# Will this change to a Trainium2 kernel pass its check?

The kernel runs 3 model parts in a row (tinystar, lstm, stablelm) on the 8 cores of one Trainium2 chip. It is written with Tile and Bass and kept as a source tree under src/, which a build step joins into one file. The check builds it, runs it in the instruction-level simulator with the race detector on, and compares the outputs with a reference. The source before the change passes.

## The change

~~~diff
--- a/src/common/plan.py
+++ b/src/common/plan.py
@@ -55,7 +55,9 @@
     ("step", 3456),
     ("y1_mine", 2048),
     ("y1", 4096),
-    ("outputs", 12288),
+    ("y0", 1536),
+    ("values", 8192),
+    ("y1_spare", 2560),
     ("sx", 2048),
     ("query_blocks", 2048),
     ("v_new", 512),
@@ -63,7 +65,6 @@
     ("top", 256),
     ("spread_max", 512),
 ])
-_share("y0", "sx")
 _share("x_raw", "query_blocks")
 _share("y2_mine", "v_new")
 _share("smix", "spread_max")
@@ -89,9 +90,11 @@
     ("y2", 4096),
 ], _gap + 20480)
 def values_spot(group):
-    if group < 6:
-        return "ring", 4096 * group if group < 4 else LATE_WEIGHTS["sq"] + 4096 * (group - 4)
-    return "keys", 4096 * (group - 6)
+    if group < 2:
+        return "values", 4096 * group
+    if group < 4:
+        return "ring", LATE_WEIGHTS["sq"] + 4096 * (group - 2)
+    return ("ring", 4096 * (group - 4)) if group < 8 else ("keys", 4096 * (group - 8))
 BANKS = {
     "wide": (0, 2, 2),
     "queries": (0, 1, 2),
--- a/src/loads.py
+++ b/src/loads.py
@@ -15,9 +15,9 @@
         Gate("kv0"), o0, *up0[:2], *keys[0:2], *up0[2:], down0[0], keys[2], down0[1], kv1, keys[3], down0[2], keys[4],
         down0[3], q1, keys[5], o1, keys[6], *up1[:2],
         Gate("kv1"), *keys[7:9], *up1[2:], *keys[9:11], *down1[:2], keys[11], down1[2], *keys[12:16], down1[3],
-        w_in, w_back, lstm_o, so, sq,
-        Gate("xt"), sk,
-        Gate("state0"), sv,
-        Gate("state1"), *values,
+        w_in, w_back, lstm_o,
+        Gate("xt"), sq,
+        Gate("state0"), sk,
+        Gate("state1"), sv, so, *values,
     ]
 
--- a/src/lstm/state.py
+++ b/src/lstm/state.py
@@ -4,10 +4,10 @@
 def load_state(core, ins):
     arena, nc = core.arena, core.nc
     h0 = arena.tile("h0", [SEQS, WIDTH], BF16, name="h0")
-    nc.sync.dma_start(out=h0[:], in_=ins["lstm_h0"][:, :].rearrange("(j c) n -> c j n", c=8))
+    nc.gpsimd.dma_start(out=h0[:], in_=ins["lstm_h0"][:, :].rearrange("(j c) n -> c j n", c=8))
     c0 = arena.tile("c0", [SEQS, P], BF16, name="c0")
     mine = ins["lstm_c0"][:, :].rearrange("(j c) (b u) -> b c j u", c=8, u=P)[bass.ds(core.pid, 1)].squeeze(0)
-    nc.sync.dma_start(out=c0[:], in_=mine)
+    nc.gpsimd.dma_start(out=c0[:], in_=mine)
     return h0, c0
 def turn_state(core, h0, c0):
     arena, nc, eye = core.arena, core.nc, core.consts.eye
--- a/src/schedule.py
+++ b/src/schedule.py
@@ -28,9 +28,9 @@
         core.consts.load("step", "spread", "split")
         late = []
         def load_rest():
-            core.stable_gains = Columns(core, "stable_gains", 8, stablelm_weights.column_vectors(ins), core.nc.sync)
+            core.stable_gains = Columns(core, "stable_gains", 8, stablelm_weights.column_vectors(ins), core.nc.gpsimd)
             rows = lstm_weights.row_vectors(ins, core.pid) + stablelm_weights.row_vectors(ins)
-            core.rows_late = Rows(core, "rows_late", rows, core.nc.sync)
+            core.rows_late = Rows(core, "rows_late", rows, core.nc.gpsimd)
             late.extend([lstm_state.load_state(core, ins), stablelm_weights.load_angles(core, ins)])
         keys = Keys(core, "turn_keys")
         x, (xt, handover_exchange) = tinystar.run(core, x, load_rest, keys.turn_groups)
@@ -43,9 +43,10 @@
         sent = []
         def between(t, rows):
             if t == 2:
-                sent.append(handover.send_output(core, y0))
                 core.spare.add(stablelm.task(core, keys, angles, rows[0], rows[1], outs[2]))
             core.spare.fill(BUDGET[t])
+            if t == 2:
+                sent.append(handover.send_output(core, y0))
             if t == 4:
                 handover.store_output(core, sent[0], outs[0])
         lstm.run(core, loaded, xt, outs[1], between)
--- a/src/stablelm/weights.py
+++ b/src/stablelm/weights.py
@@ -15,7 +15,7 @@
 def load_angles(core, ins):
     raw = core.arena.tile("angles", [P, 2, ROTARY], BF16, name="angles_raw")
     for i, name in enumerate(("cos", "sin")):
-        core.nc.sync.dma_start(out=raw[:, i, :], in_=ins[f"stablelm_{name}"][:, :].to_broadcast([P, ROTARY]))
+        core.nc.gpsimd.dma_start(out=raw[:, i, :], in_=ins[f"stablelm_{name}"][:, :].to_broadcast([P, ROTARY]))
     return raw
 def cast_angles(core, raw):
     out = core.arena.tile("angles_cast", [P, 2, ROTARY], F32, name="angles")
--- a/src/tinystar/handover.py
+++ b/src/tinystar/handover.py
@@ -27,10 +27,10 @@
     marks = exchange.send(parts, "R p f -> S p R f")
     core.stream.open("xt", marks[1])
 def send_output(core, y0):
-    rows = core.arena.tile("outputs", [P, 8, WIDTH], BF16, name="y0_all")
-    send_to_first(core, rows[:], lambda rank: rows[:, rank, :], y0[:])
+    rows = core.nc.dram_tensor("y0_first", [8 * P, WIDTH], BF16)
+    slots = rows[:, :].rearrange("(m c) d -> c m d", c=8)
+    send_to_first(core, rows[:, :], lambda rank: slots[rank], y0[:])
     return rows
 def store_output(core, rows, out):
-    target = out[:, :].rearrange("(m c) d -> m (c d)", c=8)
-    store_on_first(core, core.nc.sync, target, rows[:].rearrange("m c d -> m (c d)"))
+    store_on_first(core, core.nc.sync, out[:, :], rows[:, :])
 
~~~

## Review

The diff replaces the outputs region of src/common/plan.py with y0, values and y1_spare and rewrites values_spot. Which offsets, sizes and shared regions does the whole plan file print, and what does LATE_WEIGHTS put into the ring?

~~~text
$ cat -n src/common/plan.py | sed -n '1,80p'
1	SBUF_BYTES = 192 * 1024
2	BANK_BYTES = 2048
3	SLOT = 9216
4	SLOTS = 8
5	SPOTS = {}
6	def _lay(first, table, limit=SBUF_BYTES):
7	    for name, size in table:
8	        assert name not in SPOTS and first % 32 == 0, name
9	        SPOTS[name] = (first, size)
10	        first += size
11	    assert first <= limit, f"{table[-1][0]} ends at {first}, {first - limit} bytes too far"
12	    return first
13	def _share(name, owner):
14	    SPOTS[name] = SPOTS[owner]
15	_ring = _lay(0, [
16	    ("fixed", 32),
17	    ("consts", 2688),
18	    ("gains", 384),
19	    ("stable_gains", 128),
20	    ("angles", 32),
21	    ("rows_late", 2816),
22	    ("small", 1024),
23	    ("state", 3072),
24	    ("cell", 768),
25	    ("state_mine", 384),
26	    ("stable_gains_rows", 2048),
27	    ("h0", 2048),
28	    ("c0", 256),
29	])
30	_keys = _lay(_ring, [("ring", SLOT * SLOTS)])
31	_work = _lay(_keys, [("keys", 65536)])
32	_lay(_work, [
33	    ("kt", 4096),
34	    ("vo", 2048),
35	    ("qt", 3072),
36	    ("x", 3072),
37	    ("xn", 1536),
38	    ("h", 1536),
39	    ("kv_all", 2048),
40	    ("pt", 3072),
41	    ("mix", 1536),
42	    ("mixed", 768),
43	    ("hid", 6144),
44	    ("rows", 9728),
45	    ("wkv", 1536),
46	])
47	_share("const_raw", "hid")
48	_share("kv", "mixed")
49	_share("x_first", "mix")
50	_share("gains_rows", "x")
51	_share("y0t", "hid")
52	_late = _lay(_work, [
53	    ("xt", 9216),
54	    ("x_mine", 1536),
55	    ("step", 3456),
56	    ("y1_mine", 2048),
57	    ("y1", 4096),
58	    ("outputs", 12288),
59	    ("sx", 2048),
60	    ("query_blocks", 2048),
61	    ("v_new", 512),
62	    ("scores", 2048),
63	    ("top", 256),
64	    ("spread_max", 512),
65	])
66	_share("y0", "sx")
67	_share("x_raw", "query_blocks")
68	_share("y2_mine", "v_new")
69	_share("smix", "spread_max")
70	LATE_WEIGHTS = {"sk": 0, "sv": 8192, "w_in": 36864, "w_back": 45056, "lstm_o": 53248, "so": 55296, "sq": 63488}
71	_gap = _ring + 16384
72	_lay(_gap, [
73	    ("sxn", 2048),
74	    ("sh", 4096),
75	    ("qk", 2048),
76	    ("turning", 1024),
77	    ("product", 1024),
78	    ("sq", 512),
79	    ("angles_cast", 64),
80	], _gap + 20480)
~~~

Lines 53 to 60 put the old outputs region 20352 bytes after _work; mix (20480) and hid (22784) of the earlier table lie under its new pieces y0 and values. LATE_WEIGHTS on line 70 gives sq 63488. Which other spots and value places does the rest of the plan file add?

~~~text
$ cat -n src/common/plan.py | sed -n '81,130p'
81	_lay(_gap, [
82	    ("shifted", 2048),
83	    ("weight_blocks", 4096),
84	    ("new_diagonal", 1024),
85	    ("srec", 2048),
86	    ("smix_half", 2048),
87	    ("sx_mine", 512),
88	    ("smix_all", 4096),
89	    ("y2", 4096),
90	], _gap + 20480)
91	def values_spot(group):
92	    if group < 6:
93	        return "ring", 4096 * group if group < 4 else LATE_WEIGHTS["sq"] + 4096 * (group - 4)
94	    return "keys", 4096 * (group - 6)
95	BANKS = {
96	    "wide": (0, 2, 2),
97	    "queries": (0, 1, 2),
98	    "turn_keys": (2, 1, 2),
99	    "narrow": (4, 1, 2),
100	    "total": (6, 1, 2),
101	    "up": (4, 1, 4),
102	    "gates": (0, 1, 4),
103	    "rows": (4, 1, 1),
104	    "late": (5, 1, 2),
105	    "qkv": (5, 2, 1),
106	    "odd": (7, 1, 1),
107	}
~~~

Line 70 places the late weights by name, and the diff's values_spot places the value groups by number. Which lines of src/ use values_spot, the y0, y1 or outputs spots, y1_spare, send_to_first, store_on_first, or open a stream gate?

~~~text
$ grep -rnE 'values_spot|LATE_WEIGHTS|SPOTS|"y0|"y1|outputs"|"sx"|send_to_first|store_on_first|stream\.open|Gate\(|y1_spare|"values"' src
src/tinystar/handover.py:1:from src.common.exchange import Gather, send_to_first, store_on_first
src/tinystar/handover.py:7:    y0 = core.arena.tile("y0", [P, WIDTH], BF16, name="y0")
src/tinystar/handover.py:19:    bank = arena.bank("narrow", [P, KT, TOKENS], BF16, turn=0, name="y0t_bank")
src/tinystar/handover.py:23:        packed = arena.tile("y0t", [P, KT, hi - lo], BF16, at=at, name=f"y0t{i}")
src/tinystar/handover.py:28:    core.stream.open("xt", marks[1])
src/tinystar/handover.py:30:    rows = core.arena.tile("outputs", [P, 8, WIDTH], BF16, name="y0_all")
src/tinystar/handover.py:31:    send_to_first(core, rows[:], lambda rank: rows[:, rank, :], y0[:])
src/tinystar/handover.py:35:    store_on_first(core, core.nc.sync, target, rows[:].rearrange("m c d -> m (c d)"))
src/tinystar/project.py:28:    core.stream.open(f"kv{i}", mark)
src/common/arena.py:1:from src.common.plan import BANKS, BANK_BYTES, SPOTS
src/common/arena.py:9:        first, size = SPOTS[spot]
src/common/plan.py:5:SPOTS = {}
src/common/plan.py:8:        assert name not in SPOTS and first % 32 == 0, name
src/common/plan.py:9:        SPOTS[name] = (first, size)
src/common/plan.py:14:    SPOTS[name] = SPOTS[owner]
src/common/plan.py:51:_share("y0t", "hid")
src/common/plan.py:56:    ("y1_mine", 2048),
src/common/plan.py:57:    ("y1", 4096),
src/common/plan.py:58:    ("outputs", 12288),
src/common/plan.py:59:    ("sx", 2048),
src/common/plan.py:66:_share("y0", "sx")
src/common/plan.py:70:LATE_WEIGHTS = {"sk": 0, "sv": 8192, "w_in": 36864, "w_back": 45056, "lstm_o": 53248, "so": 55296, "sq": 63488}
src/common/plan.py:91:def values_spot(group):
src/common/plan.py:93:        return "ring", 4096 * group if group < 4 else LATE_WEIGHTS["sq"] + 4096 * (group - 4)
src/common/exchange.py:30:def send_to_first(core, out, slot, mine):
src/common/exchange.py:41:def store_on_first(core, engine, out, source):
src/lstm/step.py:53:        self.core.stream.open(f"state{self.t}", mark)
src/lstm/output.py:2:from src.common.exchange import Gather, send_to_first, store_on_first
src/lstm/output.py:22:    bank = core.arena.bank("rows", [SEQS, P], F32, name=f"y1_{t}_bank")
src/lstm/output.py:29:    rows = core.arena.tile("y1", [SEQS, 8, P], BF16, at=2048 * t, name=f"y1_{t}")
src/lstm/output.py:31:    mine = core.arena.tile("y1_mine", [SEQS, P], BF16, at=256 * t, name=f"y1_mine{t}")
src/lstm/output.py:34:    core.stream.open(f"rows{t}", mark)
src/lstm/output.py:40:    rows = core.nc.dram_tensor(f"y1_from{first}", [SEQS * n, 8 * P], BF16)
src/lstm/output.py:42:    send_to_first(core, rows[:, :], lambda rank: slots[rank], mine)
src/lstm/output.py:43:    store_on_first(core, core.nc.sync, out[SEQS * first : SEQS * (first + n), :], rows[:, :])
src/lstm/layer.py:12:    late = core.arena.tile("y1_mine", [SEQS, STEPS - EARLY, P], BF16, at=512, name="y1_mine_late")
src/lstm/weights.py:2:from src.common.plan import LATE_WEIGHTS
src/lstm/weights.py:11:    at = LATE_WEIGHTS
src/loads.py:15:        Gate("kv0"), o0, *up0[:2], *keys[0:2], *up0[2:], down0[0], keys[2], down0[1], kv1, keys[3], down0[2], keys[4],
src/loads.py:17:        Gate("kv1"), *keys[7:9], *up1[2:], *keys[9:11], *down1[:2], keys[11], down1[2], *keys[12:16], down1[3],
(52 lines in all)
~~~

The grep names src/common/exchange.py lines 30 and 41 as the definitions of send_to_first and store_on_first, and src/lstm/output.py lines 40 to 43 as a like use with dram tensors; 12 of the 52 lines of the list are not printed. How do sender, receiver and first core wait in exchange.py?

~~~text
$ cat -n src/common/exchange.py | sed -n '1,60p'
1	from concourse import mybir
2	from concourse.libnrt import ArmIdentity, PhysicalAddress, logical_to_physical_core_id
3	from concourse.replica_groups import get_dma_mask_from_physical
4	from src.common.types import CORES, GROUP
5	class Gather:
6	    def __init__(self, core, outs, stream=None):
7	        self.outs = outs
8	        self.manager = core.tc.collective(replica_groups=GROUP, shared_outs=outs, sems=len(outs), stream=stream)
9	        self.collective = self.manager.__enter__()
10	    def send(self, parts, pattern, sizes=None):
11	        cc, sent = self.collective, []
12	        for recv, out, mine in zip(cc.sems, self.outs, parts):
13	            inc = cc.remote_dma_broadcast_einops(out, mine, remote_sem=recv, repeat=pattern, sizes=sizes)
14	            sent.append((recv, inc, out))
15	        marks = [cc.wait_inc(recv, inc, acquire=[out]) for recv, inc, out in sent]
16	        self.manager.__exit__(None, None, None)
17	        return marks
18	def route_to_first(arm):
19	    rank = arm.logical % CORES
20	    phys = logical_to_physical_core_id(arm.logical - rank, arm.node_id_4)
21	    first = PhysicalAddress.from_phys(phys, arm.node_id_4)
22	    return rank, first.pnc, first.rid, get_dma_mask_from_physical(arm.pa.phys, first.phys)
23	def arriving_on_first():
24	    sums = {}
25	    for k in range(128):
26	        rank, _, _, mask = route_to_first(arm := ArmIdentity(k, n=128))
27	        sums.setdefault(arm.logical - rank, []).append(bin(mask).count("1"))
28	    (total,) = {sum(counts) for counts in sums.values()}
29	    return total
30	def send_to_first(core, out, slot, mine):
31	    tc, ties_none = core.tc, dict(stream="first", alternate_barrier_sems=True)
32	    with tc.collective(replica_groups=GROUP, shared_outs=[out], sems=2, **ties_none) as cc:
33	        recv, sent = cc.sems
34	        for arm in tc.SwitchCoreId([mybir.EngineType.Pool], n=128):
35	            rank, pid, routing_id, mask = route_to_first(arm)
36	            route = dict(pid=pid, routing_id=routing_id, dma_engine_mask=mask)
37	            cc.remote_dma(slot(rank), mine, remote_sem=recv, local_sem=sent, **route)
38	            cc.wait_inc(sent, bin(mask).count("1"), acquire_for_writing=[mine])
39	            if rank == 0:
40	                cc.wait_inc(recv, arriving_on_first(), acquire=[out])
41	def store_on_first(core, engine, out, source):
42	    engine.dma_start(out=out, in_=source, cond=core.pid < 1)
~~~

Line 38 announces sent with mine (here y0) in acquire_for_writing, and line 40 announces recv with out (here the rows) in acquire where rank is 0, by the same code for SBUF and dram. The arena grep line names src/common/arena.py as the user of SPOTS. Does arena.py tie tiles that share bytes to one another, and how?

~~~text
$ cat -n src/common/arena.py | sed -n '1,60p'
1	from src.common.plan import BANKS, BANK_BYTES, SPOTS
2	class Arena:
3	    def __init__(self, stack, tc):
4	        self.tc = tc
5	        self.sbuf = stack.enter_context(tc.sbuf_pool(name="arena", bufs=1))
6	        self.psum = stack.enter_context(tc.psum_pool(name="banks", bufs=1))
7	        self.count = 0
8	    def tile(self, spot, shape, dtype, at=0, name=None):
9	        first, size = SPOTS[spot]
10	        need = _free_bytes(shape, dtype)
11	        assert at + need <= size, f"{spot}: {at} + {need} bytes do not fit in {size}"
12	        self.count += 1
13	        return self.sbuf.tile(shape, dtype, name=name or f"{spot}_{self.count}", offset=first + at)
14	    def bank(self, role, shape, dtype, turn=0, name=None):
15	        first, width, slots = BANKS[role]
16	        assert _free_bytes(shape, dtype) <= width * BANK_BYTES, f"{role}: {shape} does not fit in {width} banks"
17	        self.count += 1
18	        bank = first + width * (turn % slots)
19	        return self.psum.tile(shape, dtype, name=name or f"{role}_{self.count}", offset=bank * BANK_BYTES)
20	def _free_bytes(shape, dtype):
21	    size = 4 if "32" in str(dtype) else 2
22	    for n in shape[1:]:
23	        size *= n
24	    return size
~~~

The diff's loads.py hunk puts late weights and values behind the gates xt, state0 and state1; src/tinystar/handover.py line 28 opens xt, and src/lstm/step.py line 53 opens state{t}. Where in src/ are Gate, the stream class, its queue engine, Keys, values and project reads defined and called?

~~~text
$ grep -rnE 'class |Gate|stream\b|loads\(|values|weights\.sq|weights\.so|spare|BUDGET|dma_start' src
src/tinystar/handover.py:28:    core.stream.open("xt", marks[1])
src/tinystar/layer.py:7:from src.tinystar.project import keys_and_values, normed, queries
src/tinystar/layer.py:12:    core.nc.sync.dma_start(out=raw[:], in_=rows[bass.ds(core.pid, 1), :, :].squeeze(0))
src/tinystar/layer.py:36:        keys_and_values(core, i, h, every, exchange)
src/tinystar/layer.py:41:            core.stream.start("up01")
src/tinystar/project.py:17:def keys_and_values(core, i, h, every, exchange):
src/tinystar/project.py:19:    w = core.stream.get(f"kv{i}")
src/tinystar/project.py:28:    core.stream.open(f"kv{i}", mark)
src/tinystar/project.py:31:    w = core.stream.get(f"q{i}")
src/tinystar/weights.py:1:from src.common.stream import Gate, Load, whole
src/tinystar/weights.py:7:def loads(ins, i):
src/tinystar/attend.py:4:class Attention:
src/tinystar/attend.py:61:    def gather_values(self, b, j):
src/tinystar/attend.py:106:                self.gather_values(b, j)
src/tinystar/residual.py:12:    w = core.stream.get(f"o{i}")
src/tinystar/residual.py:15:def feed_forward(core, i, x, h, spare, times):
src/tinystar/residual.py:21:            w = core.stream.get(f"up{i}{j // KT}")
src/tinystar/residual.py:25:            spare()
src/tinystar/residual.py:29:    weights = [core.stream.get(f"down{i}{j}") for j in range(HIDDEN // WIDTH)]
src/schedule.py:3:from src.common.stream import Stream
src/schedule.py:15:BUDGET = (2.3, 1.2, 5, 6, 6, 6, 6, 6)
src/schedule.py:21:        core.stream = Stream(core, bulk(core, ins))
src/schedule.py:22:        core.stream.start("q0")
src/schedule.py:42:        core.spare.add(keys.task())
src/schedule.py:47:                core.spare.add(stablelm.task(core, keys, angles, rows[0], rows[1], outs[2]))
src/schedule.py:48:            core.spare.fill(BUDGET[t])
src/schedule.py:52:        core.spare.finish()
src/common/arena.py:2:class Arena:
src/common/core.py:5:class Core:
src/common/core.py:10:        self.spare = Background()
src/common/core.py:11:        self.consts = self.stream = None
src/common/stream.py:6:class Load:
src/common/stream.py:9:class Gate:
src/common/stream.py:12:class Stream:
src/common/stream.py:24:            if self.next == len(self.items) or (isinstance(self.items[self.next], Gate) and self.items[self.next].name not in self.marks):
src/common/stream.py:34:        if isinstance(item, Gate):
src/common/stream.py:48:                core.nc.sync.dma_start(out=pick(tile), in_=source, max_dma_last_dim=item.run).then_inc(landed, 16)
src/common/consts.py:7:class Consts:
src/common/consts.py:32:            self.core.nc.scalar.dma_start(out=raw[:], in_=source)
src/common/plan.py:91:def values_spot(group):
(95 lines in all)
~~~

Arena.tile passes shape, dtype, name and an offset (first from SPOTS, plus at) to the pool, so arena.py itself does not tie overlapping tiles together; the grep names src/common/stream.py lines 12 to 48 as the home of the loads. What does a load there wait for before its bytes are written, and on which engine are loads and gates issued?

~~~text
$ cat -n src/common/stream.py | sed -n '1,70p'
1	from src.common.order import SYNC
2	from src.common.plan import SLOT, SLOTS
3	from src.common.types import BF16
4	SEMAPHORES = 12
5	RUN, SHORT_RUN = 1536, 256
6	class Load:
7	    def __init__(self, name, shape, parts, spot=None, at=0, run=RUN):
8	        self.name, self.shape, self.parts, self.spot, self.at, self.run = name, shape, parts, spot, at, run
9	class Gate:
10	    def __init__(self, name):
11	        self.name = name
12	class Stream:
13	    def __init__(self, core, items):
14	        self.core, self.items, self.next, self.slot, self.count = core, list(items), 0, 0, 0
15	        self.landed = [core.tc.alloc_semaphore(f"landed{i}") for i in range(SEMAPHORES)]
16	        self.tiles, self.marks, self.gate = {}, {}, None
17	    def open(self, name, mark):
18	        self.marks[name] = mark
19	    def start(self, name):
20	        while name not in self.tiles:
21	            self._step()
22	    def run_ahead(self, count):
23	        for _ in range(count):
24	            if self.next == len(self.items) or (isinstance(self.items[self.next], Gate) and self.items[self.next].name not in self.marks):
25	                return
26	            self._step()
27	    def get(self, name, ahead=4):
28	        self.start(name)
29	        self.run_ahead(ahead)
30	        return self.tiles[name]
31	    def _step(self):
32	        item, core = self.items[self.next], self.core
33	        self.next += 1
34	        if isinstance(item, Gate):
35	            self.gate = self.marks[item.name]
36	            return
37	        if item.spot is None:
38	            spot, at = "ring", self.slot % SLOTS * SLOT
39	            self.slot += 1
40	        else:
41	            spot, at = item.spot, item.at
42	        tile = core.arena.tile(spot, item.shape, BF16, at=at, name=f"w_{item.name}")
43	        landed = self.landed[self.count % SEMAPHORES]
44	        self.count += 1
45	        done = {(landed, 16 * len(item.parts)): [tile[:]]}
46	        with core.tc.tile_critical(name=f"load_{item.name}", done=done) as section:
47	            for pick, source in item.parts:
48	                core.nc.sync.dma_start(out=pick(tile), in_=source, max_dma_last_dim=item.run).then_inc(landed, 16)
49	        if self.gate is not None:
50	            core.tc.add_manual_dep(section, self.gate.ins.name, SYNC, reason="bulk loads wait for the exchange")
51	        self.tiles[item.name] = tile
52	def whole(tile):
53	    return tile[:]
~~~

The grep pointed to src/tinystar/project.py, where kv gates open and streamed weights are read; rows of stablelm were cut off in that listing. Which lines under src/stablelm get stream weights, make tiles, or make Background steps, and so read sk, sv, so, sq and the values?

~~~text
$ grep -rnE 'stream|tile\(|Load\(|values|yield|^def |    def |arena' src/stablelm
src/stablelm/output.py:6:def own_rows(core, x):
src/stablelm/output.py:7:    own = core.arena.tile("sx_mine", [P, MINE], BF16, name="sx_mine")
src/stablelm/output.py:10:def output(core, own, mix, out):
src/stablelm/output.py:11:    arena, nc = core.arena, core.nc
src/stablelm/output.py:12:    every = arena.tile("smix_all", [P, 8, 2, SEQS], BF16, name="smix_all")
src/stablelm/output.py:15:    w = core.stream.get("so")
src/stablelm/output.py:16:    bank = arena.bank("late", [P, MINE], F32, name="y2_bank")
src/stablelm/output.py:18:    mine = arena.tile("y2_mine", [P, MINE], BF16, name="y2_mine")
src/stablelm/output.py:20:    rows = arena.tile("y2", [P, 8, MINE], BF16, name="y2")
src/stablelm/layer.py:6:def task(core, keys, angles, first, second, out):
src/stablelm/layer.py:7:    arena, nc = core.arena, core.nc
src/stablelm/layer.py:10:    yield 5.0
src/stablelm/layer.py:11:    bank = yield from project.queries_keys_values(core, h)
src/stablelm/layer.py:13:    v_new = arena.tile("v_new", [P, MINE], BF16, name="v_new")
src/stablelm/layer.py:18:    yield 4.0
src/stablelm/layer.py:19:    s = yield from attend.scores(core, keys, queries)
src/stablelm/layer.py:24:    yield 6.0
src/stablelm/layer.py:25:    mix = yield from attend.mixed(core, weights, diagonal, v_new)
src/stablelm/project.py:5:def take_rows(core, first, second):
src/stablelm/project.py:6:    x = core.arena.tile("sx", [P, UNIQUE], BF16, name="sx")
src/stablelm/project.py:10:def normed(core, x):
src/stablelm/project.py:11:    arena, nc = core.arena, core.nc
src/stablelm/project.py:12:    xn = arena.tile("sxn", [P, UNIQUE], BF16, name="sxn")
src/stablelm/project.py:14:    h = arena.tile("sh", [P, 2, BLOCKS, SEQS], BF16, name="sh")
src/stablelm/project.py:16:    banks = [arena.bank("late", [P, BLOCKS // 2, SEQS], BF16, turn=j, name=f"sh_bank{j}") for j in range(2)]
src/stablelm/project.py:29:def queries_keys_values(core, h):
src/stablelm/project.py:30:    bank = core.arena.bank("qkv", [P, 3, MINE], F32, name="sqkv_bank")
src/stablelm/project.py:33:        w = core.stream.get(f"s{name}")
src/stablelm/project.py:36:        yield 2.1
src/stablelm/project.py:38:def rotated(core, bank, angles):
src/stablelm/project.py:39:    arena, nc = core.arena, core.nc
src/stablelm/project.py:40:    qk = arena.tile("qk", [P, 2 * HEADS, HEAD], F32, name="qk")
src/stablelm/project.py:46:    part = lambda i: arena.tile("turning", shape, F32, at=256 * i, name=f"turning{i}")
src/stablelm/project.py:55:def new_scores(core, qk):
src/stablelm/project.py:56:    arena, nc = core.arena, core.nc
src/stablelm/project.py:57:    product = arena.tile("product", [P, HEADS, HEAD], F32, name="product")
src/stablelm/project.py:59:    out = arena.tile("small", [P, HEADS], F32, at=384, name="new_scores")
src/stablelm/project.py:62:def turned_queries(core, qk):
src/stablelm/project.py:63:    arena, nc = core.arena, core.nc
src/stablelm/project.py:64:    out = arena.tile("query_blocks", [P, SEQS, 2, 2, 2], BF16, name="query_blocks")
(102 lines in all)
~~~

Stream lines 22 to 30 answer part: get takes up to ahead further items of the list (4 by default) in its order, and stops early at an unopened gate or at the end of the list; tile sharing in the pool was not shown. In src/stablelm/project.py, which the listing named, are sq, sk and sv read in an order, and with an ahead, that keeps values off unread weights?

~~~text
$ cat -n src/stablelm/project.py | sed -n '1,40p'
1	from src.common.matmul import accumulate
2	from src.common.norm import normalize
3	from src.common.types import ACT, ALU, BF16, F32, P, X
4	from src.stablelm.config import BLOCKS, EPS, HEAD, HEADS, MINE, ROTARY, SEQS, UNIQUE
5	def take_rows(core, first, second):
6	    x = core.arena.tile("sx", [P, UNIQUE], BF16, name="sx")
7	    core.nc.gpsimd.tensor_copy(x[0:96, :], first[:].rearrange("s r u -> s (r u)"))
8	    core.nc.vector.tensor_copy(x[96:P, :], second[0:32, :, :].rearrange("s r u -> s (r u)"))
9	    return x
10	def normed(core, x):
11	    arena, nc = core.arena, core.nc
12	    xn = arena.tile("sxn", [P, UNIQUE], BF16, name="sxn")
13	    normalize(core, xn[:], x[:], UNIQUE, EPS, "s", chunk=512)
14	    h = arena.tile("sh", [P, 2, BLOCKS, SEQS], BF16, name="sh")
15	    view = xn[:].rearrange("t (p k) -> t k p", k=BLOCKS)
16	    banks = [arena.bank("late", [P, BLOCKS // 2, SEQS], BF16, turn=j, name=f"sh_bank{j}") for j in range(2)]
17	    for k in range(BLOCKS):
18	        nc.tensor.transpose(banks[k // 4][:, k % 4, :], view[:, k, :], core.consts.eye[:])
19	    for k in range(BLOCKS // 2):
20	        for a in range(2):
21	            for j in (k, k + 4):
22	                source, out = banks[j // 4][:, j % 4, :], h[:, a, j, :]
23	                gain, bias = core.stable_gains.at("g", a, j), core.stable_gains.at("b", a, j)
24	                if j < 4:
25	                    nc.vector.tensor_scalar(out, source, gain, bias, ALU.mult, ALU.add)
26	                else:
27	                    nc.scalar.activation(out, source, ACT.Identity, bias=bias, scale=gain)
28	    return h
29	def queries_keys_values(core, h):
30	    bank = core.arena.bank("qkv", [P, 3, MINE], F32, name="sqkv_bank")
31	    ones = core.consts.ones[0:1, 0:SEQS]
32	    for i, name in enumerate(("q", "k", "v")):
33	        w = core.stream.get(f"s{name}")
34	        pairs = [(h[:, a, k, :], w[:, BLOCKS * a + k, :]) for a in range(2) for k in range(BLOCKS)]
35	        accumulate(core.nc, bank[:, i, :], pairs + [(ones, core.rows_late.at(f"s_b_{name}", 0, MINE))])
36	        yield 2.1
37	    return bank
38	def rotated(core, bank, angles):
39	    arena, nc = core.arena, core.nc
40	    qk = arena.tile("qk", [P, 2 * HEADS, HEAD], F32, name="qk")
~~~

Lines 32 to 36 show q, then k, then v, each through get with the default ahead of 4, so from the get of sq on the place of the stream pointer decides whether a value load is issued over an unread sk or sv. Which calls in src/ advance the stream, in which files, and how are the value loads built?

~~~text
$ grep -rnE 'stream\.(get|start|run_ahead|open)|ahead=|run_ahead|values|Load\(|spare\.(add|fill|finish)|between\(' src
src/tinystar/handover.py:28:    core.stream.open("xt", marks[1])
src/tinystar/layer.py:7:from src.tinystar.project import keys_and_values, normed, queries
src/tinystar/layer.py:36:        keys_and_values(core, i, h, every, exchange)
src/tinystar/layer.py:41:            core.stream.start("up01")
src/tinystar/project.py:17:def keys_and_values(core, i, h, every, exchange):
src/tinystar/project.py:19:    w = core.stream.get(f"kv{i}")
src/tinystar/project.py:28:    core.stream.open(f"kv{i}", mark)
src/tinystar/project.py:31:    w = core.stream.get(f"q{i}")
src/tinystar/weights.py:9:    kv = Load(f"kv{i}", [P, KT, 2 * HEAD], [
src/tinystar/weights.py:13:    q = Load(f"q{i}", [P, KT, WIDTH], [(whole, spread(w["q"]))])
src/tinystar/weights.py:14:    o = Load(f"o{i}", [P, KT, WIDTH], [(whole, w["o"].rearrange("(k p) n -> p k n", p=P))])
src/tinystar/weights.py:18:        ups.append(Load(f"up{i}{j}", [P, KT, WIDTH], [(whole, spread(w["up"][:, cut]))]))
src/tinystar/weights.py:19:        downs.append(Load(f"down{i}{j}", [P, KT, WIDTH], [(whole, spread(w["down"][cut, :]))]))
src/tinystar/attend.py:61:    def gather_values(self, b, j):
src/tinystar/attend.py:106:                self.gather_values(b, j)
src/tinystar/residual.py:12:    w = core.stream.get(f"o{i}")
src/tinystar/residual.py:21:            w = core.stream.get(f"up{i}{j // KT}")
src/tinystar/residual.py:29:    weights = [core.stream.get(f"down{i}{j}") for j in range(HIDDEN // WIDTH)]
src/schedule.py:22:        core.stream.start("q0")
src/schedule.py:42:        core.spare.add(keys.task())
src/schedule.py:44:        def between(t, rows):
src/schedule.py:47:                core.spare.add(stablelm.task(core, keys, angles, rows[0], rows[1], outs[2]))
src/schedule.py:48:            core.spare.fill(BUDGET[t])
src/schedule.py:52:        core.spare.finish()
src/common/stream.py:22:    def run_ahead(self, count):
src/common/stream.py:27:    def get(self, name, ahead=4):
src/common/stream.py:29:        self.run_ahead(ahead)
src/common/plan.py:91:def values_spot(group):
src/common/exchange.py:28:    (total,) = {sum(counts) for counts in sums.values()}
src/lstm/step.py:53:        self.core.stream.open(f"state{self.t}", mark)
src/lstm/output.py:34:    core.stream.open(f"rows{t}", mark)
src/lstm/layer.py:10:    w_in, w_back, w_o = stream.get("w_in"), stream.get("w_back"), stream.get("lstm_o")
src/lstm/layer.py:29:        between(t, early)
src/lstm/weights.py:13:        Load("w_in", [P, KT, 4, P], gate_blocks(ins["lstm_w_in"], pid), "ring", at["w_in"]),
src/lstm/weights.py:14:        Load("w_back", [P, KT, 4, P], gate_blocks(ins["lstm_w_back"], pid), "ring", at["w_back"]),
src/lstm/weights.py:15:        Load("lstm_o", [P, KT, P], [(whole, ins["lstm_w_o"][:, :].rearrange("(k p) n -> p k n", p=P))], "ring", at["lstm_o"]),
src/build.py:68:        self.imports = list(dict.fromkeys([m for m, _, _ in self.names.values()] + list(self.modules.values())))
src/build.py:170:    for m in LOADED.values():
src/loads.py:8:    values = [cache.value_load(ins, g) for g in range(16)]
src/loads.py:21:        Gate("state1"), *values,
(51 lines in all)
~~~

Lines listed: src/lstm/layer.py line 10 gets w_in, w_back and lstm_o, and src/loads.py line 8 builds 16 values through cache.value_load; the stablelm lines were cut off. In src/stablelm, which lines get keys, so and values, with what ahead, and do the value loads take values_spot in group order?

~~~text
$ grep -rnE 'values_spot|value_load|Load\(|stream|at\[|LATE_WEIGHTS|f"v|sync|gpsimd|range\(16\)' src/stablelm
src/stablelm/output.py:8:    core.nc.sync.dma_start(out=own[:], in_=x[:, bass.ds((core.pid % 4) * MINE, MINE)])
src/stablelm/output.py:15:    w = core.stream.get("so")
src/stablelm/output.py:22:    store_on_first(core, nc.sync, out[:, :], rows[:].rearrange("b r f -> b (r f)"))
src/stablelm/project.py:7:    core.nc.gpsimd.tensor_copy(x[0:96, :], first[:].rearrange("s r u -> s (r u)"))
src/stablelm/project.py:33:        w = core.stream.get(f"s{name}")
src/stablelm/project.py:65:    nc.gpsimd.memset(out[:], 0.0)
src/stablelm/weights.py:1:from src.common.plan import LATE_WEIGHTS
src/stablelm/weights.py:2:from src.common.stream import SHORT_RUN, Load, whole
src/stablelm/weights.py:8:    out = [Load(f"s{k}", [P, KT, MINE], halves(k), "ring", LATE_WEIGHTS[f"s{k}"], SHORT_RUN) for k in ("q", "k", "v")]
src/stablelm/weights.py:10:    return out + [Load("so", [P, KT, MINE], [(whole, o)], "ring", LATE_WEIGHTS["so"])]
src/stablelm/weights.py:18:        core.nc.sync.dma_start(out=raw[:, i, :], in_=ins[f"stablelm_{name}"][:, :].to_broadcast([P, ROTARY]))
src/stablelm/cache.py:1:from src.common.plan import values_spot
src/stablelm/cache.py:2:from src.common.stream import Load
src/stablelm/cache.py:11:    return Load(f"keys{g}", [P, GROUP_SEQS, 2, P], [(flat, group(ins["stablelm_k_past"], g))], "keys", 4096 * g)
src/stablelm/cache.py:12:def value_load(ins, g):
src/stablelm/cache.py:13:    return Load(f"values{g}", [P, GROUP_SEQS, 2, P], [(flat, group(ins["stablelm_v_past"], g))], *values_spot(g))
src/stablelm/cache.py:19:        tile = core.stream.get(f"keys{g}", ahead=1)
src/stablelm/attend.py:43:    core.nc.gpsimd.memset(out[:], 0.0)
src/stablelm/attend.py:79:            tile = core.stream.get(f"values{b // GROUP_SEQS}", ahead=1)
~~~

The grep answers: keys and values are got with ahead=1, s weights and so with 4, and src/stablelm/cache.py line 13 takes values_spot in group order. The diff moves loads, two of them sliced by core.pid, from sync to gpsimd. Where is pid made, and which engines already use it or Rows and Columns?

~~~text
$ grep -rnE 'pid\b.*=|\.pid|Columns\(|Rows\(|class Rows|class Columns|engine\.|gpsimd\.dma_start' src
src/tinystar/layer.py:12:    core.nc.sync.dma_start(out=raw[:], in_=rows[bass.ds(core.pid, 1), :, :].squeeze(0))
src/schedule.py:25:        core.gains = Columns(core, "gains", 6, tinystar_weights.column_vectors(ins), core.nc.scalar)
src/schedule.py:27:        core.rows = Rows(core, "rows", tinystar_weights.row_vectors(ins), core.nc.scalar)
src/schedule.py:31:            core.stable_gains = Columns(core, "stable_gains", 8, stablelm_weights.column_vectors(ins), core.nc.sync)
src/schedule.py:32:            rows = lstm_weights.row_vectors(ins, core.pid) + stablelm_weights.row_vectors(ins)
src/schedule.py:33:            core.rows_late = Rows(core, "rows_late", rows, core.nc.sync)
src/common/core.py:9:        self.pid = tc.nc.partition_id()
src/common/consts.py:13:            ("step", step[bass.ds(core.pid, 1), :, :].squeeze(0)),
src/common/vectors.py:2:class Columns:
src/common/vectors.py:7:            engine.dma_start(out=self.rows[self.count : self.count + v.shape[0], :], in_=v)
src/common/vectors.py:21:class Rows:
src/common/vectors.py:28:            engine.dma_start(out=out.rearrange("o (a b) -> o a b", b=v.shape[-1]) if v.ndim == 3 else out, in_=v)
src/common/exchange.py:35:            rank, pid, routing_id, mask = route_to_first(arm)
src/common/exchange.py:36:            route = dict(pid=pid, routing_id=routing_id, dma_engine_mask=mask)
src/common/exchange.py:42:    engine.dma_start(out=out, in_=source, cond=core.pid < 1)
src/lstm/output.py:12:        core.nc.sync.dma_start(out=raw[:], in_=part[:, :, bass.ds(core.pid % 6, 1), :].squeeze(2))
src/lstm/state.py:9:    mine = ins["lstm_c0"][:, :].rearrange("(j c) (b u) -> b c j u", c=8, u=P)[bass.ds(core.pid, 1)].squeeze(0)
src/loads.py:9:    w_in, w_back, lstm_o = lstm.loads(ins, core.pid)
src/stablelm/output.py:8:    core.nc.sync.dma_start(out=own[:], in_=x[:, bass.ds((core.pid % 4) * MINE, MINE)])
~~~

The grep shows pid from nc.partition_id() in src/common/core.py line 9 and pid slices on sync at several lines; consts.py line 32 issues its loads, likely with the pid-sliced step on line 13, on scalar. Still open are overlap tracking in the pool and pid slices on gpsimd. Does the changed kernel pass the check?

## Verdict

1. The change gives y0 and value groups 0 and 1 their own bytes in the old outputs region, sends y0 to a dram tensor after the t == 2 fill, reorders late loads and moves small loads to gpsimd. 2. Before, y0 shared sx, so take_rows (project.py:5-9) could not overwrite it before the send. Now y0 spans 20352-21888 and sx 32640-34688 from _work, so filling first is safe. exchange.py:38-40 still announces sent for y0, and recv on rank 0. 3. The new pieces total 1536 + 8192 + 2560 = 12288, the old size, so later offsets stay. 4. Groups 2 and 3 lie over sq (63488-71680), 4 and 5 over sk (0-8192), 6 and 7 from 8192 over sv. project.py:32-35 reads q, k, v in that order, and the new loads list values after all s weights. Get may issue a value load before the sv read is emitted; the old ahead likely did the same over sk, so Tile likely orders overlapping tiles. No lib line read proves this: open, weighs most. 5. Groups 0 and 1 cover y0t in hid (22784-28928). Their gate is state1; that every remote send of y0t has then finished is likely, not proved. 6. The sv and so gates need state1 opened; step.py:53 opens state{t}, likely before t == 2. 7. pid slices on gpsimd are unproved. The open risks come out likely harmless: passes.

Forecast: passes.

## The check

~~~text
tile_stack_tinystar_lstm_stablelm.py: 36 modules, 1323 lines
Relative error of output 0 in the simulator: 4.516e-03
Relative error of output 1 in the simulator: 4.788e-03
Relative error of output 2 in the simulator: 5.883e-03
1 passed
~~~

## What the pass rests on

The check passed, with relative errors from 4.516e-03 to 5.883e-03, without showing why. The diff split y0 from sx while moving the y0 send behind core.spare.fill. In lib/concourse, which file decides how a pool tile at a given offset waits for an older overlapping tile?

~~~text
$ grep -rnE 'waiting for tile slot|overlap|release.*tile|tile.*release|potentially conflicting' lib/concourse
(library or docs, not printed)
~~~

The grep pointed to lib/concourse/tile_scheduler_rust.pyi line 86, a docstring about the tags of tiles and releases; the waiting rule itself was not shown. In docs, what do the pages say of tiles at overlapping offsets, releases and the order of slots?

~~~text
$ grep -rnE 'offset=|released|last use|program order|tile slot|overlap.*tile|tiles? .*overlap' docs
(library or docs, not printed)
~~~

The t == 2 fill runs Background from src/schedule.py line 47 after keys.task and stablelm.task were added. Where are Background.fill and the yields of keys.task defined, so that it can be told whether take_rows is emitted within that fill?

~~~text
$ grep -rnE 'Background|def (fill|finish|add|task|turn_groups|turn)|yield|take_rows|budget|GROUP_SEQS|EARLY' src
src/tinystar/attend.py:78:    def turn(self, b):
src/tinystar/residual.py:5:def add_projected(core, x, lhs, rhs, n, bias, tag):
src/common/transpose.py:2:def turn_blocks(core, out, blocks, role, turn, name, gain=None, bias=None):
src/common/core.py:3:from src.common.tasks import Background
src/common/core.py:10:        self.spare = Background()
src/common/vectors.py:11:    def turn(self, role):
src/common/tasks.py:1:class Background:
src/common/tasks.py:4:    def add(self, task):
src/common/tasks.py:6:    def fill(self, budget):
src/common/tasks.py:7:        while budget > 0 and self.tasks:
src/common/tasks.py:12:                budget -= cost
src/common/tasks.py:13:    def finish(self, task=None):
src/lstm/output.py:5:EARLY = 2
src/lstm/layer.py:3:from src.lstm.output import EARLY, early_rows, late_rows, order_inputs, own_inputs, project_rows, store_early_rows
src/lstm/layer.py:12:    late = core.arena.tile("y1_mine", [SEQS, STEPS - EARLY, P], BF16, at=512, name="y1_mine_late")
src/lstm/layer.py:25:        if 0 < t <= EARLY:
src/lstm/layer.py:27:        elif t > EARLY:
src/lstm/layer.py:28:            project_rows(core, t - 1, x_mine, before, w_o, late[:, t - 1 - EARLY, :])
src/lstm/layer.py:32:        if t == EARLY + 1:
src/lstm/layer.py:35:    project_rows(core, STEPS - 1, x_mine, state, w_o, late[:, STEPS - 1 - EARLY, :])
src/lstm/layer.py:36:    late_rows(core, EARLY, late[:], out)
src/lstm/state.py:12:def turn_state(core, h0, c0):
src/stablelm/config.py:11:GROUP_SEQS = 8
src/stablelm/config.py:12:GROUPS = SEQS // GROUP_SEQS
src/stablelm/layer.py:6:def task(core, keys, angles, first, second, out):
src/stablelm/layer.py:8:    x = project.take_rows(core, first, second)
src/stablelm/layer.py:10:    yield 5.0
src/stablelm/layer.py:11:    bank = yield from project.queries_keys_values(core, h)
src/stablelm/layer.py:18:    yield 4.0
src/stablelm/layer.py:19:    s = yield from attend.scores(core, keys, queries)
src/stablelm/layer.py:24:    yield 6.0
src/stablelm/layer.py:25:    mix = yield from attend.mixed(core, weights, diagonal, v_new)
src/stablelm/project.py:5:def take_rows(core, first, second):
src/stablelm/project.py:36:        yield 2.1
src/stablelm/project.py:62:def turned_queries(core, qk):
src/stablelm/cache.py:4:from src.stablelm.config import GROUP_SEQS, GROUPS, SEQS
src/stablelm/cache.py:7:    return view[:, g * GROUP_SEQS : (g + 1) * GROUP_SEQS, :]
src/stablelm/cache.py:11:    return Load(f"keys{g}", [P, GROUP_SEQS, 2, P], [(flat, group(ins["stablelm_k_past"], g))], "keys", 4096 * g)
src/stablelm/cache.py:13:    return Load(f"values{g}", [P, GROUP_SEQS, 2, P], [(flat, group(ins["stablelm_v_past"], g))], *values_spot(g))
src/stablelm/cache.py:17:    def turn(self, engines="VS"):
(50 lines in all)
~~~

The src grep gives Background in src/common/tasks.py and take_rows before the 5.0 yield of task; docs/trainium-docs/programming-models/02-tile.md line 48 says that Tile adds the waits for tiles at overlapping offsets. What do lines 46 to 66 say of a later use of the older tile?

~~~text
$ cat -n docs/trainium-docs/programming-models/02-tile.md | sed -n '46,66p'
(library or docs, not printed)
~~~

The page on Tile states the waits at overlapping offsets; src/schedule.py was seen in its hunks and in grep lines, and of src/common/tasks.py the grep shows lines 1, 4, 6, 7, 12 and 13. Does fill run a task's first section, and so take_rows, in the t == 2 fill, with keys.task ahead of it?

~~~text
$ cat -n src/common/tasks.py | sed -n '1,30p'
1	class Background:
2	    def __init__(self):
3	        self.tasks = []
4	    def add(self, task):
5	        self.tasks.append(task)
6	    def fill(self, budget):
7	        while budget > 0 and self.tasks:
8	            cost = next(self.tasks[0], None)
9	            if cost is None:
10	                self.tasks.pop(0)
11	            else:
12	                budget -= cost
13	    def finish(self, task=None):
14	        while self.tasks and (task is None or task in self.tasks):
15	            self.fill(1e9) if task is None else self.fill(1e-9)
~~~

Lines 6 to 12 of src/common/tasks.py show that fill runs the queued tasks one after another until the budget is spent or none is left; whether keys.task is done by t == 2 was not shown. Line 48 of the Tile page says, for tiles placed with offset=, that a tile's first write comes only after the last use of the tiles written before it on its bytes. Does y0 back on sx, with the send still after fill, stop the kernel?

The own bytes for y0 guard the new order in src/schedule.py: at t == 2 core.spare.fill likely emits take_rows, which writes sx, before send_output uses y0 for the last time. On shared bytes the first write of sx, on gpsimd in project.py line 7, must wait for the last use of y0, while the send, in a Pool block that comes later in the program, likely cannot be placed ahead of it. The scheduler should then find no order and report a deadlock at the build.

~~~diff
--- a/src/common/plan.py
+++ b/src/common/plan.py
@@ -55,7 +55,7 @@
     ("step", 3456),
     ("y1_mine", 2048),
     ("y1", 4096),
-    ("y0", 1536),
+    ("y0_spare", 1536),
     ("values", 8192),
     ("y1_spare", 2560),
     ("sx", 2048),
@@ -65,6 +65,7 @@
     ("top", 256),
     ("spread_max", 512),
 ])
+_share("y0", "sx")
 _share("x_raw", "query_blocks")
 _share("y2_mine", "v_new")
 _share("smix", "spread_max")
~~~

The build likely stops with a deadlock from Tile's scheduler about the sx tile waiting for the release of y0; the simulator run is not reached.

~~~text
tile_stack_tinystar_lstm_stablelm.py: 36 modules, 1324 lines
E   concourse.bass_interp.DeadlockException: Deadlock detected!
E   Tile w_values2_2940 (needed by I-4893, InstRemoteWaitInc from src/common/stream.py:46) is waiting for a slot of tag 'offset=79168 bytes=4096 bufs=1 align_bytes=32' of pool 'arena' (bufs=1); live tiles on the bytes of that tag's free slots: w_sq_2040.
E   Tile sx_2477 (needed by I-2478, InstTensorCopy from src/stablelm/project.py:7) is waiting for a slot of tag 'offset=187584 bytes=2048 bufs=1 align_bytes=32' of pool 'arena' (bufs=1); live tiles on the bytes of that tag's free slots: y0_1982.
E   If tiles on the same bytes must be live at the same time, give one of them other bytes, for example with offset= or a larger ring window.
Core 0 deadlocked waiting for tile slot w_values2_2940 (space=SB, bytes=524288, tag=Some("offset=79168 bytes=4096 bufs=1 align_bytes=32_arena_95")) in I-4893
Core 0 deadlocked waiting for tile slot sx_2477 (space=SB, bytes=262144, tag=Some("offset=187584 bytes=2048 bufs=1 align_bytes=32_arena_95")) in I-2478
Core 0 deadlocked waiting for tile slot sx_2477 (space=SB, bytes=262144, tag=Some("offset=187584 bytes=2048 bufs=1 align_bytes=32_arena_95")) in I-2479
(cores stuck: [0]; every core's waits and its program are in check.log)
1 failed
~~~

## Why

In src/schedule.py the change moves send_output, which reads y0, behind core.spare.fill at t == 2, and src/common/plan.py gives y0 bytes apart from sx. With y0 put back on the bytes of sx and the send left there, Tile's scheduler reported a deadlock at the build: sx, needed by the copy at src/stablelm/project.py:7, waited for a slot while y0 was live. Tile w_values2 also waited, for w_sq. The runs do not isolate the new value places, the load order and gates, the move to gpsimd or the dram tensor y0_first; they passed together. In these runs, y0 on the bytes of sx held with its send ahead of adding the stablelm task and failed with the send after the fill, while y0 on separate bytes held with that later send.

Read before the verdict: src/common/plan.py:1-80, src/common/plan.py:81-130, src/common/exchange.py:1-60, src/common/arena.py:1-60, src/common/stream.py:1-70, src/stablelm/project.py:1-40.
